# Will this change to a Trainium2 kernel pass its check?

The kernel runs 4 model parts in a row (eva02, gmlpl, whispd, pythia410) on the 8 cores of one Trainium2 chip. It is written with Tile and Bass and kept as a source tree under src/, which a build step joins into one file. The check builds it, runs it in the instruction-level simulator with the race detector on, and compares the outputs with a reference. The source before the change passes.

## The change

~~~diff
--- a/src/eva02/ffn.py
+++ b/src/eva02/ffn.py
@@ -6,12 +6,12 @@
 from src.eva02 import config as c
 class Gate:
     def __init__(self, env, s, p, k, w, pair_of, free=None):
-        self.env, self.s, self.p, self.w, self.pair_of, self.done = env, s, p, w, pair_of, {}
-        nc = env.nc
-        for i, pair in pair_of.items():
+        self.env, self.s, self.p, self.k, self.w, self.pair_of, self.done = env, s, p, k, w, pair_of, {}
+    def biases(self):
+        for pair in self.pair_of.values():
             for g in range(2):
-                nc.tensor.matmul(env.arena.pair(pair, c.FF)[:, g, :], lhsT=k.ones[:], rhs=p.bgu[:, g, :], start=True, stop=False)
-        s.keep(s.now("pe"), k.ones)
+                mm = self.env.nc.tensor.matmul(self.env.arena.pair(pair, c.FF)[:, g, :], lhsT=self.k.ones[:], rhs=self.p.bgu[:, g, :], start=True, stop=False)
+        self.s.keep(self.s.pe(mm), self.k.ones)
     def part(self, i, kt):
         nc, p, w = self.env.nc, self.p, self.w
         ps = self.env.arena.pair(self.pair_of[i], c.FF)
@@ -50,6 +50,7 @@
         self.env, self.p, self.k, self.w, self.pair, self.i = env, p, k, w, pair, w.n - 1
     def start(self, s):
         self.gate = Gate(self.env, s, self.p, self.k, self.w, {self.i: self.pair})
+        self.gate.biases()
         for kt in range(c.KT):
             self.gate.block(kt)
         prime(self.env, s, self.k, Act.Silu)
--- a/src/eva02/steps.py
+++ b/src/eva02/steps.py
@@ -79,10 +79,15 @@
     g = ffn.Gate(env, s, p, k, w, {i: pair_of[i] for i in slots})
     ready = None
     if 0 in slots:
-        ready = turn_slots(env, s, k, w.rows, w.ht, (4, 5, 6), p.cols2, "g_m", "b_m", (1, 3, 5), g.block, extra=extra)
+        def ahead():
+            g.biases()
+            if extra:
+                extra()
+        ready = turn_slots(env, s, k, w.rows, w.ht, (4, 5, 6), p.cols2, "g_m", "b_m", (1, 3, 5), g.block, extra=ahead)
         s.keep(ready[-3:], pairs[2], pairs[3])
         s.keep(ready, p.cols2.cols)
     else:
+        g.biases()
         for kt in range(c.KT):
             g.block(kt)
     for i in slots:
--- a/src/pythia410/attention.py
+++ b/src/pythia410/attention.py
@@ -53,17 +53,18 @@
     nc = env.nc
     ps = env.arena.bank(banks[0], 2 * c.B).rearrange("p (b h) -> p b h", h=2)
     new = env.arena.bank(banks[1], 2 * c.B)
+    wait(nc.tensor, new_ready)
+    t = s.pe(nc.tensor.matmul(new, lhsT=k.ones[:], rhs=p.pn[:], start=True, stop=True))
     wait(nc.tensor, ready)
     for b in range(c.B):
         part, at = divmod(b, c.SPLIT[0])
         mm = nc.tensor.matmul(ps[:, b, :], lhsT=p.vc[part][:, at, :], rhs=p.pt[:, b::c.B], start=True, stop=True)
-    wait(nc.tensor, new_ready)
-    t = s.pe(nc.tensor.matmul(new, lhsT=k.ones[:], rhs=p.pn[:], start=True, stop=True))
     wait(nc.vector, t)
     for h in range(2):
         rows = slice(64 * h, 64 * h + 64)
         u = s.dve(nc.vector.tensor_tensor(out=p.new[rows, :], in0=new[rows, h * c.B:(h + 1) * c.B], in1=p.vt[rows, :], op=Alu.mult))
-    wait(nc.vector, u)
+    t = s.pe(mm)
+    wait(nc.vector, t, u)
     for h in range(2):
         rows = slice(64 * h, 64 * h + 64)
         u = s.dve(nc.vector.tensor_tensor(out=p.mixt[rows, :], in0=ps[rows, :, h], in1=p.new[rows, :], op=Alu.add))
--- a/src/schedule.py
+++ b/src/schedule.py
@@ -40,8 +40,10 @@
     w.cols.clear(env)
     eload.first(env, e, stream)
     wload.mask(env, w)
+    wload.source(env, w, stream)
     eload.second(env, e, stream)
-    wload.source(env, w, stream)
+    wload.small(env, w, stream)
+    wload.attention_weights(env, w, stream)
     eva.project(env, k, e, pipe)
     Source(env, w, k, env.fill)
     eload.third(env, e, stream)
@@ -49,15 +51,16 @@
         eva.attend(env, pipe, 4, turn_over=True)
         m.scatter(ea.part[:], a=16)
     gload.win(env, g, stream, after=ea.land)
-    eva.columns(env, k, e.cols2, w.cols, warmers=5)
     k.select(env)
+    eva.attend(env, pipe, 1)
+    eva.columns(env, k, e.cols2, w.cols)
     with meet(env, "a", *[r[:] for r in ea.rows]) as m:
-        eva.attend(env, pipe, 3)
+        eva.attend(env, pipe, 2)
         eva.own_rows(env, k, e, pipe)
         for part in ea.xn:
             m.gather(part[:], SPREAD, a=16)
     gload.rows(env, g, stream, after=ea.rows[-1])
-    wload.attention_weights(env, w, stream)
+    gload.wout(env, g, stream)
     with meet(env, "b", eb.land[:]) as m:
         eva.attend(env, pipe)
         m.scatter(eb.part[:], a=16)
@@ -69,10 +72,10 @@
         eva.own_norm(env, k, e, "b", 2)
         m.gather(eb.xn[0][:], SPREAD, a=16)
     eva.pieces(env, 3, (7, 6, 0))
-    gload.wout(env, g, stream, after=eb.rows[0])
     with meet(env, "a", ea.land[:]) as m:
         eva.down(env, k, e, "a")
         m.scatter(ea.part[:], a=16)
+    wload.ffn_weights(env, w, stream, after=ea.land)
     eva.gate_and_seeds(env, k, e, 1)
     with meet(env, "a", *[r[:] for r in ga.rows], env.y0[0:2]) as m:
         eva.finish(env, k, e, "a", 1, OwnNorm(env, ga))
@@ -91,7 +94,6 @@
         m.gather(ga.st_rows[:], STATS)
     wenter.residual_rows(env, w)
     eva.store(env, ea)
-    wload.ffn_weights(env, w, stream)
     wload.output_weights(env, w, stream, "o", after=ga.st_all)
     pload.down(env, q, stream, 0)
     gmlp.project_main(env, k, g, "a")
@@ -130,17 +132,16 @@
         whisp.join(env, k, w, enter)
         m.gather(w.xn2[:], whisp.TO_ALL)
         m.gather(gb.st_rows[:], STATS)
-    with meet(env, "b", eb.land[:, 2:3, :]) as m:
-        m.scatter(eb.part[:, 2:3, :], a=16)
     pload.up(env, q, stream, after=w.xn)
     pload.values(env, q, stream, 1)
     pload.bias_rows(env, q, stream)
     gmlp.store(env, ga)
     eva.columns(env, k, q.cols)
     pythia.turn_keys(env, k, q, pcache.CHUNKS[:3], warmers=3)
-    with meet(env, "a", w.land[:, 0, :], w.y[:]) as m:
+    with meet(env, "a", w.land[:, 0, :], eb.land[:, 2:3, :], w.y[:]) as m:
         whisp.feed_forward(env, k, w, lambda s: pcache.clear(env, s, q))
         m.scatter(w.pd[:], whisp.TO_OWNERS, a=wc.OWN)
+        m.scatter(eb.part[:, 2:3, :], a=16)
         whisp.seed_finish(env, k, w)
         gmlp.norm_gate(env, k, g, "b")
         pythia.turn_keys(env, k, q, pcache.CHUNKS[3:], (4, 5), (0, 1, 2))
--- a/src/whispd/load.py
+++ b/src/whispd/load.py
@@ -6,8 +6,9 @@
     s = env.src
     stream.load(
         [(p.mem, p.mem[:], s("whispd_mem").rearrange("(i p) d -> p i d", p=128))],
-        [(p.wckv, p.wckv[:, :, i, :], by_k(env, n)) for i, n in enumerate(("ck", "cv"))],
-        p.cols.loads() + [(p.bv, p.bv[:, i, :], s("whispd_b_" + n).unsqueeze(0)) for i, n in enumerate(("v", "cv"))])
+        [(p.wckv, p.wckv[:, :, i, :], by_k(env, n)) for i, n in enumerate(("ck", "cv"))])
+def small(env, p, stream):
+    stream.load(p.cols.loads() + [(p.bv, p.bv[:, i, :], env.src("whispd_b_" + n).unsqueeze(0)) for i, n in enumerate(("v", "cv"))])
 def attention_weights(env, p, stream, after=None):
     s = env.src
     stream.load(
--- a/src/whispd/steps.py
+++ b/src/whispd/steps.py
@@ -57,7 +57,7 @@
         seed_rows(env, s, ps, [(k.ones[:, :c.OWN], p.brow[1]), (mine, p.hi), (mine, p.lo)])
         def beside():
             prime(env, s, k, Act.Gelu_apprx_tanh)
-            env.fill.put(s, 2, (7, 6))
+            env.fill.put(s, 1)
         u = cross_attention.weigh(env, s, p, 4, cross_attention.join(env, s, p, k, beside))
         ticks = back(env, s, ps, p.cmixt, p.wco, u)
         s.keep(ticks[-1], p.cmixt, p.wco, p.brow[1], p.hi, p.lo, k.own[c.OWN], k.ones)
~~~

## Review

The diff reorders loads, sections and one scatter in src/schedule.py, and matmuls in other files. From its hunks: what is the order of the opening phases in src/schedule.py, and which tiles does each meeting there name?

~~~text
$ cat -n src/schedule.py | sed -n '1,80p'
1	from concourse import mybir
2	from concourse.mybir import dt
3	from src.common.constants import Constants
4	from src.common.env import Env
5	from src.common.exchange import SPREAD, STATS, meet
6	from src.common.stream import Stream
7	from src.common.warm import Fill
8	from src.eva02 import config as ec
9	from src.eva02 import load as eload
10	from src.eva02 import steps as eva
11	from src.eva02.attention import Pipeline
12	from src.eva02.ffn import LastSlot, normalize
13	from src.eva02.pieces import Pieces as EvaPieces
14	from src.eva02.plan import Plan as EvaPlan
15	from src.gmlpl import config as gc
16	from src.gmlpl import load as gload
17	from src.gmlpl import steps as gmlp
18	from src.gmlpl.enter import OwnNorm
19	from src.gmlpl.output import own_rows
20	from src.gmlpl.pieces import Enter, Pieces as GmlpPieces
21	from src.gmlpl.plan import Plan as GmlpPlan
22	from src.pythia410 import cache as pcache
23	from src.pythia410 import config as pc
24	from src.pythia410 import load as pload
25	from src.pythia410 import steps as pythia
26	from src.pythia410.plan import Plan as PythiaPlan
27	from src.whispd import config as wc
28	from src.whispd import enter as wenter
29	from src.whispd import load as wload
30	from src.whispd import steps as whisp
31	from src.whispd.plan import Plan as WhispPlan
32	from src.whispd.source import Source
33	ZONES = (("const", 1792), ("front", 43520), ("main", 22528), ("wave_a", 33920), ("wave_b", 44288), ("side", 58496), ("link", 8192))
34	ORDERED = {mybir.EngineType.PE, mybir.EngineType.Activation, mybir.EngineType.DVE, mybir.EngineType.Pool}
35	TO_DRAM = "R (b a) d -> S b (R a) d"
36	def program(env, k, stream, e, g, w, q):
37	    ea, eb, ga, gb = e.w["a"], e.w["b"], g.w["a"], g.w["b"]
38	    pipe = Pipeline(env, e, k, 2)
39	    e.cols2.clear(env)
40	    w.cols.clear(env)
41	    eload.first(env, e, stream)
42	    wload.mask(env, w)
43	    eload.second(env, e, stream)
44	    wload.source(env, w, stream)
45	    eva.project(env, k, e, pipe)
46	    Source(env, w, k, env.fill)
47	    eload.third(env, e, stream)
48	    with meet(env, "a", ea.land[:]) as m:
49	        eva.attend(env, pipe, 4, turn_over=True)
50	        m.scatter(ea.part[:], a=16)
51	    gload.win(env, g, stream, after=ea.land)
52	    eva.columns(env, k, e.cols2, w.cols, warmers=5)
53	    k.select(env)
54	    with meet(env, "a", *[r[:] for r in ea.rows]) as m:
55	        eva.attend(env, pipe, 3)
56	        eva.own_rows(env, k, e, pipe)
57	        for part in ea.xn:
58	            m.gather(part[:], SPREAD, a=16)
59	    gload.rows(env, g, stream, after=ea.rows[-1])
60	    wload.attention_weights(env, w, stream)
61	    with meet(env, "b", eb.land[:]) as m:
62	        eva.attend(env, pipe)
63	        m.scatter(eb.part[:], a=16)
64	    with meet(env, "a", ea.st_all[:]) as m:
65	        eva.gate_and_sums(env, k, e, 2)
66	        m.gather(ea.st_rows[:], STATS)
67	    eva.low(env, e, "a")
68	    with meet(env, "b", eb.rows[0][:]) as m:
69	        eva.own_norm(env, k, e, "b", 2)
70	        m.gather(eb.xn[0][:], SPREAD, a=16)
71	    eva.pieces(env, 3, (7, 6, 0))
72	    gload.wout(env, g, stream, after=eb.rows[0])
73	    with meet(env, "a", ea.land[:]) as m:
74	        eva.down(env, k, e, "a")
75	        m.scatter(ea.part[:], a=16)
76	    eva.gate_and_seeds(env, k, e, 1)
77	    with meet(env, "a", *[r[:] for r in ga.rows], env.y0[0:2]) as m:
78	        eva.finish(env, k, e, "a", 1, OwnNorm(env, ga))
79	        for part in ga.xn:
80	            m.gather(part[:], SPREAD, a=16)
~~~

Lines 36 to 80 show the opening phases: weights for the attention load at line 60 after gload.rows, and eva.columns at line 52 runs before eva.attend(env, pipe, 3). From the later hunks: which meetings and writes stand around the scatter of eb.part that moves from meeting b to meeting a?

~~~text
$ cat -n src/schedule.py | sed -n '81,160p'
81	        m.gather(ea.out[:], TO_DRAM, a=16)
82	    last = LastSlot(env, e, k, eb, 0)
83	    with meet(env, "b", eb.st_all[:]) as m:
84	        eva.gate(env, k, e, "b", [1], (0, 2))
85	        eva.gate_last(env, last)
86	        gmlp.ahead(env, k, g)
87	        eva.finish_last(env, last)
88	        m.gather(eb.st_rows[:], STATS)
89	    with meet(env, "a", ga.st_all[:]) as m:
90	        gmlp.project_in(env, k, g, "a", main=False)
91	        m.gather(ga.st_rows[:], STATS)
92	    wenter.residual_rows(env, w)
93	    eva.store(env, ea)
94	    wload.ffn_weights(env, w, stream)
95	    wload.output_weights(env, w, stream, "o", after=ga.st_all)
96	    pload.down(env, q, stream, 0)
97	    gmlp.project_main(env, k, g, "a")
98	    eva.collect_hidden(env, k, e, "b")
99	    down = EvaPieces(env, e, k, eb)
100	    down.down(env.fill)
101	    with meet(env, "a", w.land[:, 0, :], ga.land[:], w.xb[:], env.y1[0:2], eb.land[:, 0:2, :], w.mg[:]) as m:
102	        gmlp.mix(env, k, g, lambda s: normalize(env, s, eb, None))
103	        m.scatter(g.part3[:], whisp.TO_OWNERS, a=wc.OWN)
104	        gmlp.partials(env, k, g)
105	        m.scatter(ga.part[:], a=16)
106	        whisp.enter_rows(env, k, w, g.bout, 1)
107	        m.gather(w.y1[:], whisp.TO_ALL)
108	        eva.pieces(env, 2, (7, 5))
109	        gmlp.finish(env, k, g, "a", ea.out, 1)
110	        m.gather(ga.out[:], TO_DRAM, a=16)
111	        whisp.self_norm(env, k, w)
112	        m.scatter(eb.part[:, 0:2, :], a=16)
113	        whisp.self_attend(env, k, w)
114	        pload.keys(env, q, stream, pcache.CHUNKS[:3], after=w.ht)
115	        m.gather(w.mix[:], STATS)
116	    down.rest(env.fill)
117	    enter = Enter(env, g, k, gb)
118	    with meet(env, "a", gb.rows[0][:], w.pays[:]) as m:
119	        norm = OwnNorm(env, gb)
120	        eva.finish(env, k, e, "b", 2, norm)
121	        whisp.cross_enter(env, k, w, lambda s: norm.apply(s, eb.out, None))
122	        m.gather(gb.xn[0][:], SPREAD, a=16)
123	        whisp.cross_attend(env, k, w)
124	        m.scatter(w.pay[:], "R (S a) n -> S a R n", a=wc.OWN)
125	    wload.output_weights(env, w, stream, "co", after=w.mixt)
126	    pload.keys(env, q, stream, pcache.CHUNKS[3:])
127	    pload.down(env, q, stream, 1)
128	    pload.attention_weights(env, q, stream, after=w.pays)
129	    with meet(env, "a", w.xn[:], gb.st_all[:]) as m:
130	        whisp.join(env, k, w, enter)
131	        m.gather(w.xn2[:], whisp.TO_ALL)
132	        m.gather(gb.st_rows[:], STATS)
133	    with meet(env, "b", eb.land[:, 2:3, :]) as m:
134	        m.scatter(eb.part[:, 2:3, :], a=16)
135	    pload.up(env, q, stream, after=w.xn)
136	    pload.values(env, q, stream, 1)
137	    pload.bias_rows(env, q, stream)
138	    gmlp.store(env, ga)
139	    eva.columns(env, k, q.cols)
140	    pythia.turn_keys(env, k, q, pcache.CHUNKS[:3], warmers=3)
141	    with meet(env, "a", w.land[:, 0, :], w.y[:]) as m:
142	        whisp.feed_forward(env, k, w, lambda s: pcache.clear(env, s, q))
143	        m.scatter(w.pd[:], whisp.TO_OWNERS, a=wc.OWN)
144	        whisp.seed_finish(env, k, w)
145	        gmlp.norm_gate(env, k, g, "b")
146	        pythia.turn_keys(env, k, q, pcache.CHUNKS[3:], (4, 5), (0, 1, 2))
147	        whisp.finish(env, k, w)
148	        m.gather(w.y2own[:], whisp.TO_ALL)
149	    pload.values(env, q, stream, 0, after=w.y)
150	    with meet(env, "b", env.y0[2:5]) as m:
151	        eva.finish_rest(env, k, e, 1)
152	        m.gather(eb.out[:], TO_DRAM, a=16)
153	    pcache.tables(env, q)
154	    GmlpPieces(env, g, k, gb).output(env.fill)
155	    eva.pieces(env, 3)
156	    with meet(env, "a", gb.land[:], q.land[:, 0, :], env.y1[2:4], q.y[:]) as m:
157	        pythia.tokens(env, k, q, w.y)
158	        eva.pieces(env, len(env.fill.left))
159	        m.scatter(gb.part[:], a=16)
160	        whisp.store(env, w)
~~~

The diff calls eva.attend and eva.columns in a new order and defers the bias matmuls in src/eva02/steps.py when 0 is in slots. From that hunk: what do attend and columns do, and which bank does columns take?

~~~text
$ cat -n src/eva02/steps.py | sed -n '1,80p'
1	from concourse.mybir import ActivationFunctionType as Act
2	from src.common import shared_stats
3	from src.common.rows import turn_slots
4	from src.common.section import Section, wait
5	from src.common.warm import prime, warm
6	from src.eva02 import config as c
7	from src.eva02 import ffn, front, own
8	def project(env, k, p, pipe):
9	    pairs, a = env.arena.pairs, env.arena
10	    w, wb = p.w["a"], p.w["b"]
11	    with Section(env, "eva_front") as s:
12	        warm(env, s, k, 12)
13	        tabs = front.Tables(env, s, p, k)
14	        normed = front.norm(env, s, p, {3: tabs.small})
15	        tabs.expand()
16	        ready = front.turn(env, s, p, k, normed, tabs)
17	        raw, qraw = front.keys_queries(env, s, p, w, ready)
18	        tabs.turn(ready)
19	        kr = front.Rotation(env, s, p, p.raw[:], p.kk[:], slice(0, c.TOKENS), a.pair(2, front.HALF), p.turnsin[0][:])
20	        qa = front.Rotation(env, s, p, w.raw[:], w.q[:], slice(0, 256), a.bank(3, 256), p.turnsin[1][:, :256])
21	        qb = front.Rotation(env, s, p, wb.raw[:], wb.q[:], slice(256, 640), a.bank(5, 384), p.turnsin[0][:, :384])
22	        qa.swap(qraw, ready)
23	        kr.swap(raw, ready)
24	        qbraw = front.queries(env, s, p, wb, 7, tabs.copied, None)
25	        kr.cosine(raw, tabs.done, on_pool=True)
26	        qa.cosine(qraw, tabs.done)
27	        qa.sine()
28	        kr.sine()
29	        qa.add()
30	        kr.add()
31	        pipe.use(s).begin([qa.done, kr.done], [raw, [qa.read, qraw]])
32	        qb.swap(qbraw, kr.read)
33	        vdone = front.values(env, s, p, [tabs.copied, qbraw], ready)
34	        qb.cosine(qbraw, tabs.done)
35	        qb.sine(kr.done)
36	        qb.add()
37	        s.keep(kr.done, p.raw, p.kk)
38	        s.keep(qa.done, w.raw, w.q)
39	        s.keep(qb.done, wb.raw, wb.q)
40	        s.keep(s.now("pe"), p.ht, p.wk, p.wq, p.wv, p.rot, k.ident)
41	        s.keep(vdone, p.v, pairs[3], pairs[4])
42	        s.keep(raw, pairs[0])
43	        s.keep([qa.read, qraw], pairs[1])
44	        s.keep([kr.read, qb.read], pairs[2])
45	        s.keep(qb.done, *p.turnsin, p.cos, p.sin, p.cols.cols)
46	        s.keep(vdone, p.cols.cols, p.bq8)
47	def columns(env, k, *sets, warmers=0):
48	    with Section(env, "columns") as s:
49	        for cols in sets:
50	            t = cols.turn(env, k.ident, s)
51	            s.keep(t, cols.cols, *env.arena.homes([cols.bank]))
52	        s.used[7] = t
53	        warm(env, s, k, warmers)
54	def pieces(env, n, banks=(7, 6)):
55	    if n:
56	        with Section(env, "pieces") as s:
57	            env.fill.put(s, n, banks)
58	def attend(env, pipe, rounds=None, turn_over=False):
59	    with Section(env, "eva_attend") as s:
60	        pipe.use(s)
61	        pipe.run(rounds) if rounds else pipe.finish()
62	        if turn_over:
63	            pipe.turn_over()
64	def own_rows(env, k, p, pipe):
65	    pair = pipe.take()[0]
66	    with Section(env, "eva_own_a") as s:
67	        own.seed_attention(env, s, p, k, p.w["a"], pair)
68	        ticks = own.sum_attention(env, s, k, p.w["a"], pair)
69	        own.norm_attention(env, s, k, p.w["a"], pair, ticks, pipe.use(s))
70	def own_norm(env, k, p, wave, pair):
71	    with Section(env, f"eva_own_{wave}") as s:
72	        own.norm_attention(env, s, k, p.w[wave], pair, [None, None])
73	def low(env, p, wave):
74	    with Section(env, f"eva_low_{wave}") as s:
75	        own.low(env, s, p.w[wave])
76	def gate_slots(env, s, k, p, w, slots, pair_of=(0, 1, 0), extra=None, beside=None):
77	    pairs = env.arena.pairs
78	    prime(env, s, k, Act.Silu)
79	    g = ffn.Gate(env, s, p, k, w, {i: pair_of[i] for i in slots})
80	    ready = None
~~~

Lines 50 to 52 of src/eva02/steps.py write each set to its cols.bank, keep the homes of that bank, and set s.used[7] before any warmers. The change puts this after one attend step. From eva.attend and pipe: which banks does Pipeline hold across sections, and how are they ordered with others?

~~~text
$ cat -n src/eva02/attention.py | sed -n '1,80p'
1	from concourse.mybir import AluOpType as Alu
2	from concourse.mybir import ActivationFunctionType as Act
3	from src.common.env import AX
4	from src.common.section import wait
5	from src.common.warm import warm
6	from src.eva02 import config as c
7	HALF = c.TOKENS // 2
8	class Pipeline:
9	    def __init__(self, env, p, k, warmers=0):
10	        self.env, self.nc, self.p, self.k = env, env.nc, p, k
11	        self.warmers = warmers
12	        self.units = [(p.w[w], i, h) for w, slots in c.WAVES.items() for i in range(len(slots)) for h in range(c.HEADS)]
13	        self.n = len(self.units)
14	        self.round, self.turn, self.pair_of, self.ahead = 0, 0, [], False
15	        self.rows, self.last = [], False
16	    def use(self, s):
17	        self.s = s
18	        self.scored, self.top, self.expd, self.normed, self.turned, self.copied, self.valued = ({} for _ in range(7))
19	        self.mixed, self.freed = {}, [None, None]
20	        return self
21	    def take(self):
22	        pair, self.turn = self.turn % 2, self.turn + 1
23	        return pair, self.freed[pair]
24	    def give(self, pair, tick):
25	        self.freed[pair] = tick
26	    def scores(self, u):
27	        w, slot, h = self.units[u]
28	        nc, p, rows = self.nc, self.p, slice(64 * h, 64 * h + 64)
29	        pair, free = self.take()
30	        self.pair_of.append(pair)
31	        ps = self.env.arena.pair(pair, HALF)
32	        wait(nc.tensor, free)
33	        for i in range(2):
34	            mm = nc.tensor.matmul(ps[:, i, :], lhsT=w.q[rows, slot * 128:(slot + 1) * 128], rhs=p.kk[rows, i * HALF:(i + 1) * HALF], start=True, stop=True)
35	        t = self.scored[u] = self.s.pe(mm)
36	        self.s.keep(t, w.q, p.kk, self.env.arena.pairs[pair])
37	    def maximum(self, u):
38	        nc, p, pair = self.nc, self.p, self.pair_of[u]
39	        wait(nc.vector, self.scored.get(u), self.expd.get(u - 2))
40	        t = self.top[u] = self.s.dve(nc.vector.tensor_reduce(out=p.neg[u % 2][:], in_=self.env.arena.pair(pair, HALF), axis=AX.XY, op=Alu.max, negate=True))
41	        self.s.keep(t, p.neg[u % 2], self.env.arena.pairs[pair])
42	    def exponential(self, u):
43	        nc, p, pair, i = self.nc, self.p, self.pair_of[u], u % 2
44	        wait(nc.scalar, self.top.get(u), self.turned.get(u - 2))
45	        t = self.expd[u] = self.s.act(nc.scalar.activation(out=p.p[i][:].rearrange("p (i n) -> p i n", i=2), in_=self.env.arena.pair(pair, HALF), func=Act.Exp, bias=p.neg[i][:], accum_out=p.sum[i][:]))
46	        self.give(pair, t)
47	        self.s.keep(t, p.neg[i], p.p[i], p.sum[i], self.env.arena.pairs[pair])
48	    def normalize(self, u):
49	        nc, p, i = self.nc, self.p, u % 2
50	        wait(nc.vector, self.expd.get(u))
51	        wait(nc.vector, self.s.dve(nc.vector.reciprocal(p.sum[i][:], p.sum[i][:])))
52	        t = self.normed[u] = self.s.dve(nc.vector.tensor_scalar(out=p.p[i][:], in0=p.p[i][:], scalar1=p.sum[i][:], scalar2=None, op0=Alu.mult))
53	        self.s.keep(t, p.p[i], p.sum[i])
54	    def transpose(self, u):
55	        nc, p = self.nc, self.p
56	        pt = self.env.arena.bank16(4 + u % 2, c.TOKENS)
57	        wait(nc.tensor, self.normed.get(u), self.copied.get(u - 2))
58	        for j in range(c.SLOTS):
59	            mm = nc.tensor.transpose(pt[:, j * 128:(j + 1) * 128], p.p[u % 2][:, j * 128:(j + 1) * 128], self.k.ident[:])
60	        t = self.turned[u] = self.s.pe(mm)
61	        self.s.keep(t, p.p[u % 2], self.k.ident, self.env.arena.pairs[2])
62	    def copy(self, u):
63	        nc, p, i = self.nc, self.p, u % 2
64	        pt = self.env.arena.bank16(4 + i, c.TOKENS)
65	        if u % 3 == 0 or self.env.fill.left:
66	            wait(nc.vector, self.turned.get(u), self.valued.get(u - 2))
67	            t = self.s.dve(nc.vector.tensor_copy(p.pt[i][:], pt))
68	        else:
69	            wait(nc.scalar, self.turned.get(u), self.valued.get(u - 2))
70	            t = self.s.act(nc.scalar.copy(p.pt[i][:], pt))
71	        self.copied[u] = t
72	        self.s.keep(t, p.pt[i], self.env.arena.pairs[2])
73	    def values(self, u):
74	        w, slot, h = self.units[u]
75	        nc, p, rows = self.nc, self.p, slice(64 * h, 64 * h + 64)
76	        mix = self.env.arena.bank(6, 128)
77	        wait(nc.tensor, self.copied.get(u), self.mixed.get(u // 2 - 1), self.s.used.get(6))
78	        for j in range(c.SLOTS):
79	            mm = nc.tensor.matmul(mix[rows, :], lhsT=p.v[:, j, rows], rhs=p.pt[u % 2][:, j * 128:(j + 1) * 128], start=j == 0, stop=j == c.SLOTS - 1)
80	        t = self.valued[u] = self.s.pe(mm)
~~~

Line 50 of src/eva02/steps.py calls cols.turn on sets whose bank decides the hazard with the pipeline. From that name: what does turn write and read in src/common/columns.py, and where is its bank chosen?

~~~text
$ cat -n src/common/columns.py | sed -n '1,50p'
1	from src.common.arena import BF16, F32
2	from src.common.section import wait
3	class Columns:
4	    def __init__(self, env, zone, prefix, bank, vectors):
5	        self.first, n, self.widths = {}, 0, {}
6	        for name, ap, width in vectors:
7	            self.first[name], self.widths[name] = n, width
8	            n += ap.shape[0] // width
9	        assert n <= 128
10	        self.rows = zone.take(f"{prefix}_rows", [n, 128], BF16)
11	        self.cols = zone.take(f"{prefix}_cols", [128, n], F32)
12	        self.n, self.bank, self.vectors = n, bank, vectors
13	    def clear(self, env):
14	        env.nc.vector.memset(self.rows[:], 0.0)
15	    def loads(self):
16	        out = []
17	        for name, ap, width in self.vectors:
18	            k, at = ap.shape[0] // width, self.first[name]
19	            out.append((self.rows, self.rows[at:at + k, :width], ap.rearrange("(k w) -> k w", w=width)))
20	        return out
21	    def turn_pe(self, env, ident, s):
22	        t = s.pe(env.nc.tensor.transpose(env.arena.bank16(self.bank, self.n), self.rows[:], ident[:self.n, :self.n]))
23	        s.keep(t, ident, self.rows)
24	        return t
25	    def turn_dve(self, env, s, turned):
26	        wait(env.nc.vector, turned)
27	        t = s.dve(env.nc.vector.tensor_copy(self.cols[:], env.arena.bank16(self.bank, self.n)))
28	        s.keep(t, self.cols)
29	        return t
30	    def turn(self, env, ident, s):
31	        return self.turn_dve(env, s, self.turn_pe(env, ident, s))
32	    def block(self, name, n):
33	        return self.cols[:, self.first[name]:self.first[name] + n]
34	    def __call__(self, name, j=0, rows=None):
35	        at = self.first[name] + j
36	        return self.cols[:rows or self.widths[name], at:at + 1]
~~~

src/eva02/steps.py uses env.arena: its pairs at line 9, bank at line 20 and homes at line 51. From that name: do arena.pair and arena.bank return fixed PSUM homes?

~~~text
$ cat -n src/common/arena.py | sed -n '1,60p'
1	from concourse import mybir
2	BF16, F32, U8 = mybir.dt.bfloat16, mybir.dt.float32, mybir.dt.uint8
3	WIDTH = {BF16: 2, F32: 4, U8: 1}
4	BASE = 16512
5	TOP = 229312
6	HOME = (0, 0, 1, 1, 2, 2, 3, 4)
7	class Zone:
8	    def __init__(self, nc, name, start, end):
9	        self.nc, self.name, self.start, self.end, self.at, self.high = nc, name, start, end, start, start
10	    def take(self, name, shape, dtype=BF16):
11	        size = WIDTH[dtype]
12	        for n in shape[1:]:
13	            size *= n
14	        size = (size + 31) // 32 * 32
15	        assert self.at + size <= self.end, f"zone {self.name}: {name} needs {size} bytes, {self.end - self.at} left"
16	        tensor = self.nc.alloc_sbuf_tensor_at(name, list(shape), dtype, offset=self.at)
17	        self.at += size
18	        self.high = max(self.high, self.at)
19	        return tensor
20	    def rewind(self, to=None):
21	        self.at = self.start if to is None else to
22	class Arena:
23	    def __init__(self, nc, zones):
24	        self.nc = nc
25	        assert nc.sbuf_base <= BASE
26	        self.slab = nc.alloc_sbuf_tensor("arena", [128, TOP - nc.sbuf_base], U8)
27	        at, self.zones = BASE, {}
28	        for name, size in zones:
29	            self.zones[name] = Zone(nc, name, at, at + size)
30	            at += size
31	        assert at <= TOP, f"zones reach {at - TOP} bytes past the end"
32	        self.pairs = [nc.alloc_psum_tensor(f"banks{i}", [128, 1 + (i < 3), 512], F32) for i in range(5)]
33	    def __getitem__(self, name):
34	        return self.zones[name]
35	    def homes(self, banks):
36	        return [self.pairs[i] for i in sorted({HOME[b] for b in banks})]
37	    def bank(self, i, n=512, rows=128):
38	        return self.pairs[HOME[i]][:rows, i % 2 if i < 6 else 0, :n]
39	    def bank16(self, i, n=1024, rows=128):
40	        return self.pairs[HOME[i]][:].bitcast(BF16)[:rows, i % 2 if i < 6 else 0, :n]
41	    def pair(self, i, n=512, rows=128):
42	        return self.pairs[i][:rows, :, :n]
~~~

Lines 26 to 48 put scores in pair 0 or 1 and free them at the exponential; arena.HOME puts bank 7 in pairs[4] and bank 6 in pairs[3]; columns.py writes cols.bank with no wait of its own. What results does Pipeline.run leave in PSUM at a section's end, and what does turn_over do?

~~~text
$ cat -n src/eva02/attention.py | sed -n '73,150p'
73	    def values(self, u):
74	        w, slot, h = self.units[u]
75	        nc, p, rows = self.nc, self.p, slice(64 * h, 64 * h + 64)
76	        mix = self.env.arena.bank(6, 128)
77	        wait(nc.tensor, self.copied.get(u), self.mixed.get(u // 2 - 1), self.s.used.get(6))
78	        for j in range(c.SLOTS):
79	            mm = nc.tensor.matmul(mix[rows, :], lhsT=p.v[:, j, rows], rhs=p.pt[u % 2][:, j * 128:(j + 1) * 128], start=j == 0, stop=j == c.SLOTS - 1)
80	        t = self.valued[u] = self.s.pe(mm)
81	        self.s.keep(t, p.v, p.pt[u % 2], self.env.arena.pairs[3])
82	        if h == 1:
83	            wait(nc.scalar, t)
84	            t = self.mixed[u // 2] = self.s.act(nc.scalar.activation(out=w.mixt[:, slot * 128:(slot + 1) * 128], in_=mix, func=Act.Identity, bias=p.cols("b_v")))
85	            self.s.keep(t, w.mixt, p.cols.cols, self.env.arena.pairs[3])
86	            for half in range(2):
87	                self.rows.append(lambda s, bank, half=half: self.out(s, bank, w, slot, half, u // 2))
88	            if w.name == "a" or self.last:
89	                self.urge_rows()
90	    def urge_rows(self):
91	        while self.rows:
92	            self.env.fill.urge(self.rows.pop(0))
93	    def out(self, s, bank, w, slot, half, i):
94	        nc, p, ps, cols = self.nc, self.p, self.env.arena.bank(bank), slice(half * 512, half * 512 + 512)
95	        wait(nc.tensor, self.mixed.get(i) if s is self.s else None)
96	        t = s.pe(nc.tensor.matmul(ps, lhsT=w.mixt[:, slot * 128:(slot + 1) * 128], rhs=p.wo[:, cols], start=True, stop=True))
97	        yield
98	        on_dve = bank % 2 == 0
99	        wait(nc.vector if on_dve else nc.scalar, t)
100	        u = s.dve(nc.vector.tensor_copy(w.part[:, slot, cols], ps)) if on_dve else s.act(nc.scalar.copy(w.part[:, slot, cols], ps))
101	        s.keep(t, w.mixt, p.wo)
102	        s.keep(u, w.part)
103	        return u
104	    def begin(self, ready, freed):
105	        self.freed = freed
106	        wait(self.nc.tensor, ready)
107	        for u in range(2):
108	            self.scores(u)
109	        for u in range(2):
110	            self.maximum(u)
111	            self.exponential(u)
112	        self.ahead = True
113	    def run(self, rounds):
114	        for _ in range(rounds):
115	            r = self.round
116	            if r + 1 < self.n and not self.ahead:
117	                self.maximum(r + 1)
118	                self.exponential(r + 1)
119	            self.round, self.ahead = r + 1, False
120	            if r + 2 < self.n:
121	                self.scores(r + 2)
122	            self.env.fill.put(self.s) or warm(self.env, self.s, self.k, self.warmers)
123	            if r < self.n:
124	                self.normalize(r)
125	                self.transpose(r)
126	            if 0 <= r - 1 < self.n:
127	                self.copy(r - 1)
128	                self.values(r - 1)
129	    def turn_over(self):
130	        r, self.round = self.round, self.round + 1
131	        self.env.fill.put(self.s)
132	        self.copy(r - 1)
133	        self.values(r - 1)
134	        self.maximum(r + 1)
135	        self.scores(r + 2)
136	        self.env.fill.put(self.s, 2, (7, 6))
137	        warm(self.env, self.s, self.k, 4)
138	        self.exponential(r + 1)
139	        self.normalize(r)
140	        self.transpose(r)
141	    def finish(self):
142	        self.last = True
143	        self.urge_rows()
144	        self.run(self.n + 1 - self.round)
145	        self.env.fill.put(self.s, len(self.env.fill.first), (7, 6, 1, 0))
~~~

columns.py takes the bank as an argument at line 4 and stores it at line 12, and e.cols2, w.cols, q.cols are turned in the diff. From that class: which bank does each Columns get, and who uses s.used?

~~~text
$ grep -rnE 'Columns\(|cols2|\.used\b|def (put|keep|load|wait|meet|scatter|gather)\b|zone\.rewind|rewind\(|wgu|\.wdn|w1\b|wup' src
src/gmlpl/plan.py:27:        self.cols = Columns(env, a["link"], "g", 6, vec)
src/gmlpl/plan.py:29:            a["wave_" + w].rewind()
src/schedule.py:39:    e.cols2.clear(env)
src/schedule.py:52:    eva.columns(env, k, e.cols2, w.cols, warmers=5)
src/common/warm.py:7:    wait(env.nc.tensor, s.used.get(BANK))
src/common/warm.py:24:    def put(self, s, n=1, banks=(BANK,), hold=False):
src/common/warm.py:30:            wait(self.env.nc.tensor, *(s.used.values() if needs else [s.used.get(bank)]))
src/common/warm.py:43:                s.used[held[0]] = stop.value
src/common/section.py:19:def wait(engine, *ticks):
src/common/section.py:29:        self.lines, self.kept, self.used, self.primed = env.lines, {}, {}, None
src/common/section.py:55:    def keep(self, ticks, *tensors):
src/common/arena.py:20:    def rewind(self, to=None):
src/common/stream.py:8:    def load(self, *groups, queue="sp", after=None):
src/common/exchange.py:13:    def gather(self, src, pattern, **sizes):
src/common/exchange.py:15:    def scatter(self, src, pattern=SCATTER, **sizes):
src/common/exchange.py:18:def meet(env, stream, *dsts):
src/whispd/plan.py:13:        self.wup = t("w_wup", [128, c.KT, c.FF])
src/whispd/plan.py:26:        a["side"].rewind(at)
src/whispd/plan.py:33:        a["side"].rewind(at)
src/whispd/plan.py:42:        self.cols = Columns(env, a["side"], "w", 7, vec)
src/whispd/plan.py:46:        zone.rewind(env.main_free)
src/whispd/plan.py:50:        zone.rewind(at)
src/whispd/plan.py:53:        zone.rewind(at)
src/whispd/plan.py:56:        zone.rewind(after)
src/whispd/plan.py:61:        zone.rewind(at)
src/whispd/plan.py:80:        zone.rewind(start)
src/whispd/plan.py:82:        zone.rewind(start)
src/whispd/plan.py:85:        zone.rewind(start)
src/whispd/plan.py:87:        zone.rewind(start)
src/whispd/ffn.py:11:            mm = nc.tensor.matmul(ps, lhsT=p.wup[:, kt, m * 128:(m + 1) * 128], rhs=p.ht[:, kt, :], start=kt == 0, stop=kt == c.KT - 1)
src/whispd/ffn.py:15:    s.keep(t, p.ht, p.wup)
src/whispd/load.py:18:    stream.load([(p.wup, p.wup[:], by_k(env, "up"))], [(p.wdown, p.wdown[:], by_k(env, "down"))], after=after)
src/pythia410/output.py:11:            mm = nc.tensor.matmul(ps[:, m, :], lhsT=p.wup[:, kt, m * 128:(m + 1) * 128], rhs=p.hm[:, kt, :], start=kt == 0, stop=kt == c.KT - 1)
src/pythia410/output.py:13:    s.keep(t, p.wup, p.hm)
src/pythia410/plan.py:9:        zone.rewind()
src/pythia410/plan.py:13:        zone.rewind(env.block_diagonal)
src/pythia410/plan.py:15:        a["front"].rewind()
src/pythia410/plan.py:19:        a["front"].rewind(env.gmlp_positions[0])
src/pythia410/plan.py:23:        zone.rewind()
src/pythia410/plan.py:33:        self.cols = Columns(env, zone, "p", 6, vec)
(65 lines in all)
~~~

The diff moves wload.attention_weights and wload.ffn_weights earlier and splits wload.source. From those names and the zones in src/schedule.py line 33: in which zones do the whispd tiles lie?

~~~text
$ grep -rnE 'take\(|\[\"(front|main|wave_a|wave_b|side|link|const)\"\]|\.at\b' src/whispd
src/whispd/plan.py:8:        t = a["side"].take
src/whispd/plan.py:11:        env.whisp_kept = a["side"].at
src/whispd/plan.py:15:        at = a["side"].at
src/whispd/plan.py:18:        env.whisp_source = at, a["side"].at
src/whispd/plan.py:23:        at = a["side"].at
src/whispd/plan.py:26:        a["side"].rewind(at)
src/whispd/plan.py:29:        at = env.whisp_outputs = a["side"].at
src/whispd/plan.py:32:        end = a["side"].at
src/whispd/plan.py:33:        a["side"].rewind(at)
src/whispd/plan.py:36:        assert a["side"].at == end
src/whispd/plan.py:42:        self.cols = Columns(env, a["side"], "w", 7, vec)
src/whispd/plan.py:45:        zone = env.arena["main"]
src/whispd/plan.py:48:        at = zone.at
src/whispd/plan.py:52:        after = zone.at
src/whispd/plan.py:58:        at = zone.at
src/whispd/plan.py:60:        env.whisp_y = at, zone.at
src/whispd/plan.py:78:        zone = env.arena["wave_a"]
~~~

The grep for Columns( was cut before src/eva02, but w.cols has bank 7. Pipeline.transpose puts unit u in bank 4 + u % 2; run copies it one round later, so one of banks 4 and 5 is live between attend sections. Which bank does e.cols2 take?

~~~text
$ grep -rnE 'Columns\(|HEADS *=|HEADS,|WAVES *=|SLOTS *=' src/eva02
src/eva02/config.py:2:SLOTS = len(ORDER)
src/eva02/config.py:6:HEADS = 2
src/eva02/config.py:13:WAVES = {"a": (0, 1), "b": (2, 3, 4)}
src/eva02/front.py:48:                dst = p.csx[:, i].rearrange("p s (h e two) -> p s h e two", h=c.HEADS, two=2)[:, :, :, :, two]
src/eva02/front.py:49:                src = p.cs[:, i].unsqueeze(2).to_broadcast([128, c.SLOTS, c.HEADS, 32])
src/eva02/plan.py:28:        self.cols2 = Columns(env, a["main"], "e2", 6, vec)
src/eva02/plan.py:44:        self.cols = Columns(env, a["main"], "e", 6, [(n, s("eva02_" + n), 128) for n in ("b_q", "b_k", "b_v")])
~~~

The earlier grep showed zone marks and rewinds of whispd in src/whispd/plan.py, from line 8 on, but not the tiles between them. From wload calls in the diff: which tiles overlap those whose loads now start earlier?

~~~text
$ cat -n src/whispd/plan.py | sed -n '1,62p'
1	from src.common.arena import F32
2	from src.common.columns import Columns
3	from src.common.norm import NormBuffers
4	from src.whispd import config as c
5	class Plan:
6	    def __init__(self, env, k):
7	        a, s = env.arena, env.src
8	        t = a["side"].take
9	        self.wckv = t("w_wckv", [128, c.KT, 2, c.COLS])
10	        self.wqkv = t("w_wqkv", [128, c.KT, 3, c.COLS])
11	        env.whisp_kept = a["side"].at
12	        self.wcq = t("w_wcq", [128, c.KT, c.COLS])
13	        self.wup = t("w_wup", [128, c.KT, c.FF])
14	        self.wdown = t("w_wdown", [128, c.FK, c.D])
15	        at = a["side"].at
16	        self.ckt = [t(f"w_ckt{g}", [n, c.SRC]) for g, (_, n) in enumerate(c.GROUPS)]
17	        self.cv = t("w_cv", [128, c.ST, c.COLS])
18	        env.whisp_source = at, a["side"].at
19	        self.bv = t("w_bv", [1, 2, c.COLS])
20	        self.brow = [t(f"w_brow{i}", [1, c.D]) for i in range(3)]
21	        self.mask = t("w_mask", [c.T, c.T])
22	        self.pay = t("w_pay", [c.T, c.PAY], F32)
23	        at = a["side"].at
24	        self.pd = t("w_pd", [c.T, c.D])
25	        self.y2own = t("w_y2own", [c.OWN, c.D])
26	        a["side"].rewind(at)
27	        self.hi = t("w_hi", [c.T, c.D])
28	        self.lo = t("w_lo", [c.T, c.D])
29	        at = env.whisp_outputs = a["side"].at
30	        self.mem = t("w_mem", [128, c.ST, c.D])
31	        self.memt = t("w_memt", [128, c.KT, c.SRC])
32	        end = a["side"].at
33	        a["side"].rewind(at)
34	        self.wo = t("w_wo", [128, c.KT, c.D])
35	        self.wco = t("w_wco", [128, c.KT, c.D])
36	        assert a["side"].at == end
37	        self.hid = t("w_hid", [128, c.FK, c.T])
38	        self.land = t("w_land", [c.T, 1, c.D])
39	        vec = [(n, s("whispd_" + n), 128) for n in ("g_a", "b_a", "g_c", "b_c", "g_m", "b_m", "b_up")]
40	        for n in ("b_q", "b_k", "b_cq", "b_ck"):
41	            vec += [(f"{n}{g}", env.ins["whispd_" + n][x:x + m], m) for g, (x, m) in enumerate(c.GROUPS)]
42	        self.cols = Columns(env, a["side"], "w", 7, vec)
43	        self.tokens(env, k)
44	    def tokens(self, env, k):
45	        zone = env.arena["main"]
46	        zone.rewind(env.main_free)
47	        t = zone.take
48	        at = zone.at
49	        self.mix = t("w_mix", [c.HALF, c.COLS])
50	        zone.rewind(at)
51	        self.pays = t("w_pays", [c.OWN, 8, c.PAY], F32)
52	        after = zone.at
53	        zone.rewind(at)
54	        self.x0 = t("w_x0", [c.OWN, c.D])
55	        self.y1 = t("w_y1", [c.OWN, c.D])
56	        zone.rewind(after)
57	        self.xn2 = t("w_xn2", [c.OWN, c.D])
58	        at = zone.at
59	        self.y = t("w_y", [c.T, c.D])
60	        env.whisp_y = at, zone.at
61	        zone.rewind(at)
62	        self.xb = t("w_xb", [c.T, c.D])
~~~

The sections read so far use s.keep, s.used and wait, which the earlier grep found in src/common/section.py lines 19 to 55. What does a Section order at its start and end, and does keep on a tensor protect values left across sections?

~~~text
$ cat -n src/common/section.py | sed -n '1,80p'
1	from collections import namedtuple
2	Tick = namedtuple("Tick", "line n")
3	class Line:
4	    def __init__(self, tc, name, step=1):
5	        self.sem, self.step, self.n = tc.alloc_semaphore(name), step, 0
6	    def mark(self, inst):
7	        inst.then_inc(self.sem, self.step)
8	        self.n += self.step
9	        return Tick(self, self.n)
10	    @property
11	    def now(self):
12	        return Tick(self, self.n)
13	def flat(ticks):
14	    for t in ticks:
15	        if isinstance(t, (list, tuple)) and not isinstance(t, Tick):
16	            yield from flat(t)
17	        elif t is not None:
18	            yield t
19	def wait(engine, *ticks):
20	    top = {}
21	    for t in flat(ticks):
22	        if t.n > top.get(t.line, 0):
23	            top[t.line] = t.n
24	    for line, n in top.items():
25	        engine.wait_ge(line.sem, n)
26	class Section:
27	    def __init__(self, env, name):
28	        self.env, self.name, self.done = env, name, {}
29	        self.lines, self.kept, self.used, self.primed = env.lines, {}, {}, None
30	    def __enter__(self):
31	        for line in self.lines.values():
32	            line.n = 0
33	        self.guard = self.env.tc.tile_critical(name=self.name, done=self.done)
34	        self.guard.__enter__()
35	        return self
36	    def __exit__(self, *error):
37	        if error[0] is None:
38	            self.env.fill.settle(self)
39	            for (_, line), (ap, n) in self.kept.items():
40	                self.done.setdefault((line.sem, n), []).append(ap)
41	            for line in self.lines.values():
42	                if line.n:
43	                    self.done.setdefault((line.sem, line.n), [])
44	        return self.guard.__exit__(*error)
45	    def pe(self, inst):
46	        return self.lines["pe"].mark(inst)
47	    def act(self, inst):
48	        return self.lines["act"].mark(inst)
49	    def dve(self, inst):
50	        return self.lines["dve"].mark(inst)
51	    def pool(self, inst):
52	        return self.lines["pool"].mark(inst)
53	    def now(self, name):
54	        return self.lines[name].now
55	    def keep(self, ticks, *tensors):
56	        for tick in flat([ticks]):
57	            for tensor in tensors:
58	                key = tensor.name, tick.line
59	                if tick.n > self.kept.get(key, (None, 0))[1]:
60	                    self.kept[key] = tensor[:], tick.n
~~~

src/eva02/plan.py line 28 gives e.cols2 bank 6, which is also the bank of Pipeline.values. Other results: mem and memt share bytes with wo and wco, not with wckv, wup or wdown (src/whispd/plan.py lines 9 to 36), and a keep hands a section's ticks to its done table and saves no contents. The question for the check: does a half mix in bank 6 get overwritten without a race or a refusal?

## Verdict

1. The change puts eva.columns after attend(1); before, it followed attend(4, turn_over=True).
2. run(4) takes rounds 0 to 3 and turn_over takes round 4 with values(3) (attention.py 113-133). Unit 3 has h=1, so line 84 copies bank 6 to mixt. Bank 6 held nothing live for the old columns.
3. attend(1) is round 5 and calls values(4). Unit 4 is wave b, slot 0, h=0: it fills rows 0 to 63 of bank 6, and line 82 leaves them until values(5) in the next attend section.
4. e.cols2 has bank 6 (eva02/plan.py 28). columns.py 22 transposes over all 128 rows there. values(5) then rewrites rows 64 to 127, and line 84 copies the overwritten rows 0 to 63 into wave b's mixt. Both sections keep pairs[3] (attention.py 81, steps.py 51), so the accesses are likely ordered and no race is reported; bfloat16 vectors read as float32 are likely finite. This risk weighs most and should fire.
5. Banks 4 and 5 and the score pairs are not touched: w.cols has bank 7, in pairs[4].
6. Open, not read: stream queue orders of the moved loads, the eb.part scatter in meeting a, the deferred gate biases, fill.put(s, 1), and the pythia matmul order with new_ready. None was seen to fail; each weighs less than step 4.

Forecast: wrong values.

## The check

~~~text
tile_stack_eva02_gmlpl_whispd_pythia410.py: 50 modules, 2749 lines
Relative error of output 0 in the simulator: 1.132e-01
Relative error of output 1 in the simulator: 1.255e-01
Relative error of output 2 in the simulator: 7.832e-03
Relative error of output 3 in the simulator: 8.294e-03
E   AssertionError: relative error 1.131992e-01 > 2e-2 in output 0
E   assert 0.11319916099034211 < 0.02
1 failed
~~~

## Finding the cause

The check printed errors of 0.113 in output 0 and 0.126 in output 1, with no race or refusal, as the half mix left in bank 6 would likely give. From the hunk at eva.columns in src/schedule.py: what lines stand around the new attend steps in the changed source?

~~~text
$ cat -n src/schedule.py | sed -n '44,80p'
44	    eload.second(env, e, stream)
45	    wload.small(env, w, stream)
46	    wload.attention_weights(env, w, stream)
47	    eva.project(env, k, e, pipe)
48	    Source(env, w, k, env.fill)
49	    eload.third(env, e, stream)
50	    with meet(env, "a", ea.land[:]) as m:
51	        eva.attend(env, pipe, 4, turn_over=True)
52	        m.scatter(ea.part[:], a=16)
53	    gload.win(env, g, stream, after=ea.land)
54	    k.select(env)
55	    eva.attend(env, pipe, 1)
56	    eva.columns(env, k, e.cols2, w.cols)
57	    with meet(env, "a", *[r[:] for r in ea.rows]) as m:
58	        eva.attend(env, pipe, 2)
59	        eva.own_rows(env, k, e, pipe)
60	        for part in ea.xn:
61	            m.gather(part[:], SPREAD, a=16)
62	    gload.rows(env, g, stream, after=ea.rows[-1])
63	    gload.wout(env, g, stream)
64	    with meet(env, "b", eb.land[:]) as m:
65	        eva.attend(env, pipe)
66	        m.scatter(eb.part[:], a=16)
67	    with meet(env, "a", ea.st_all[:]) as m:
68	        eva.gate_and_sums(env, k, e, 2)
69	        m.gather(ea.st_rows[:], STATS)
70	    eva.low(env, e, "a")
71	    with meet(env, "b", eb.rows[0][:]) as m:
72	        eva.own_norm(env, k, e, "b", 2)
73	        m.gather(eb.xn[0][:], SPREAD, a=16)
74	    eva.pieces(env, 3, (7, 6, 0))
75	    with meet(env, "a", ea.land[:]) as m:
76	        eva.down(env, k, e, "a")
77	        m.scatter(ea.part[:], a=16)
78	    wload.ffn_weights(env, w, stream, after=ea.land)
79	    eva.gate_and_seeds(env, k, e, 1)
80	    with meet(env, "a", *[r[:] for r in ga.rows], env.y0[0:2]) as m:
~~~

Moving the columns section between attend steps leaves the total at three steps. From src/eva02/steps.py line 50: where in src/eva02 is cols2 read, so that a later turn still precedes those reads?

~~~text
$ grep -rnE 'cols2|w\.cols|p\.cols\(' src/eva02
src/eva02/front.py:42:        self.bq8 = s.dve(nc.vector.tensor_scalar(out=p.bq8[:], in0=p.cols("b_q"), scalar1=0.125, scalar2=None, op0=Alu.mult))
src/eva02/front.py:108:    raw = s.act(nc.scalar.activation(out=p.raw[:].rearrange("p (h n) -> p h n", h=2), in_=ps, func=Act.Identity, bias=p.cols("b_k")))
src/eva02/front.py:110:    qraw = s.dve(nc.vector.tensor_scalar(out=w.raw[:], in0=pq, scalar1=p.cols("b_q"), scalar2=0.125, op0=Alu.add, op1=Alu.mult))
src/eva02/plan.py:28:        self.cols2 = Columns(env, a["main"], "e2", 6, vec)
src/eva02/steps.py:86:        ready = turn_slots(env, s, k, w.rows, w.ht, (4, 5, 6), p.cols2, "g_m", "b_m", (1, 3, 5), g.block, extra=ahead)
src/eva02/steps.py:88:        s.keep(ready, p.cols2.cols)
src/eva02/steps.py:132:            s.keep(s.now("act"), p.cols2.cols)
src/eva02/attention.py:84:            t = self.mixed[u // 2] = self.s.act(nc.scalar.activation(out=w.mixt[:, slot * 128:(slot + 1) * 128], in_=mix, func=Act.Identity, bias=p.cols("b_v")))
src/eva02/pieces.py:24:        u = s.act(nc.scalar.activation(out=w.hidt[:, j, :], in_=ps, func=Act.Identity, scale=p.cols2("g_hid", j), bias=p.cols2("b_hid", j)))
src/eva02/pieces.py:26:        s.keep(u, w.hidt, p.cols2.cols)
src/eva02/ffn.py:80:            ready.append(s.act(nc.scalar.activation(out=w.hidt[:, j, :], in_=ps, func=Act.Identity, scale=p.cols2("g_hid", j), bias=p.cols2("b_hid", j))))
src/eva02/ffn.py:83:            ready.append(s.dve(nc.vector.tensor_scalar(out=w.hidt[:, j, :], in0=ps, scalar1=p.cols2("g_hid", j), scalar2=p.cols2("b_hid", j), op0=Alu.mult, op1=Alu.add)))
src/eva02/load.py:14:    stream.load([(p.wo, p.wo[:], s("eva02_w_o"))], p.cols2.loads())
~~~

cols2 is read in src/eva02/steps.py, pieces.py and ffn.py, in gate and later work. w.cols is turned in the same section and Source is given env.fill, from which the attend steps put pieces. From schedule.py line 48: does a piece of Source read w.cols?

~~~text
$ grep -rnE . src/whispd/source.py
1:from concourse.mybir import ActivationFunctionType as Act
2:from src.common.section import wait
3:from src.whispd import config as c
4:class Source:
5:    def __init__(self, env, p, k, fill):
6:        self.env, self.nc, self.p, self.k = env, env.nc, p, k
7:        for kt in range(c.KT):
8:            fill.add(lambda s, bank, kt=kt: self.turn(s, bank, kt))
9:        for g, halves in ((0, (0,)), (0, (1,)), (1, (0, 1))):
10:            fill.add(lambda s, bank, g=g, halves=halves: self.keys(s, bank, g, halves), needs=halves == (0,))
11:        for i in range(c.ST):
12:            fill.add(lambda s, bank, i=i: self.values(s, bank, i))
13:    def turn(self, s, bank, kt):
14:        nc, p = self.nc, self.p
15:        ps = self.env.arena.bank16(bank, c.SRC)
16:        for i in range(c.ST):
17:            tr = nc.tensor.transpose(ps[:, i * 128:(i + 1) * 128], p.mem[:, i, kt * 128:(kt + 1) * 128], self.k.ident[:])
18:        t = s.pe(tr)
19:        yield
20:        wait(nc.scalar, t)
21:        u = s.act(nc.scalar.copy(p.memt[:, kt, :], ps))
22:        s.keep(t, p.mem, self.k.ident)
23:        s.keep(u, p.memt)
24:        return u
25:    def keys(self, s, bank, g, halves):
26:        nc, p, (x, m) = self.nc, self.p, c.GROUPS[g]
27:        ps = [self.env.arena.bank(bank, 384)[64 * i:64 * i + m] for i in range(len(halves))]
28:        for kt in range(c.KT):
29:            for i, h in enumerate(halves):
30:                mm = nc.tensor.matmul(ps[i], lhsT=p.wckv[:, kt, 0, x:x + m], rhs=p.memt[:, kt, h * 384:(h + 1) * 384], start=kt == 0, stop=kt == c.KT - 1)
31:        t = s.pe(mm)
32:        yield
33:        wait(nc.scalar, t)
34:        for i, h in enumerate(halves):
35:            u = s.act(nc.scalar.activation(out=p.ckt[g][:, h * 384:(h + 1) * 384], in_=ps[i], func=Act.Identity, bias=p.cols(f"b_ck{g}")))
36:        s.keep(t, p.wckv, p.memt)
37:        s.keep(u, p.ckt[g], p.cols.cols)
38:        return u
39:    def values(self, s, bank, i):
40:        nc, p = self.nc, self.p
(51 lines in all)
~~~

The pieces are put through env.fill, whose put stands in src/common/warm.py line 24. From Pipeline.run's fill.put: how many pieces go out per round, on which bank?

~~~text
$ cat -n src/common/warm.py | sed -n '1,80p'
1	from src.common.section import wait
2	BANK = 7
3	def warm(env, s, k, n):
4	    if not n:
5	        return None
6	    from_ident = k.ident[:].unsqueeze(1).to_broadcast([128, 4, 128])
7	    wait(env.nc.tensor, s.used.get(BANK))
8	    for _ in range(n):
9	        mm = env.nc.tensor.matmul(env.arena.bank(BANK), lhsT=k.ident[:], rhs=from_ident, start=True, stop=True)
10	    t = s.pe(mm)
11	    s.keep(t, k.ident, *env.arena.homes([BANK]))
12	    return t
13	def prime(env, s, k, func):
14	    wait(env.nc.scalar, s.primed)
15	    s.primed = s.act(env.nc.scalar.activation(out=k.prime[:], in_=k.ones[:, :1], func=func))
16	    s.keep(s.primed, k.prime, k.ones)
17	class Fill:
18	    def __init__(self, env):
19	        self.env, self.first, self.left, self.held = env, [], [], []
20	    def add(self, work, needs=False):
21	        self.left.append((work, needs))
22	    def urge(self, work):
23	        self.first.append((work, False))
24	    def put(self, s, n=1, banks=(BANK,), hold=False):
25	        found = bool(self.first or self.left)
26	        for i in range(min(n, len(self.first) + len(self.left))):
27	            bank = banks[i % len(banks)]
28	            work, needs = (self.first or self.left).pop(0)
29	            self.settle(s, None if needs else bank)
30	            wait(self.env.nc.tensor, *(s.used.values() if needs else [s.used.get(bank)]))
31	            body = work(s, bank)
32	            next(body)
33	            self.held.append((bank, body))
34	            if not hold:
35	                self.settle(s, bank)
36	        return found
37	    def settle(self, s, bank=None):
38	        for held in [h for h in self.held if bank in (None, h[0])]:
39	            self.held.remove(held)
40	            try:
41	                next(held[1])
42	            except StopIteration as stop:
43	                s.used[held[0]] = stop.value
44	                s.keep(stop.value, *self.env.arena.homes([held[0]]))
~~~

Source.keys (source.py line 35) does read p.cols, after KT turn pieces. Fill.put pops urged rows first; rounds 0 to 2 put three turn pieces, and round 3 and turn_over put the four urged rows of wave a. A second round before the columns puts a fifth turn piece: how large is KT in whispd?

~~~text
$ grep -rnE . src/whispd/config.py
1:ALL8 = ("core_a", "core_b", "hbm")
2:HEADS4 = ("core_b", "hbm")
3:D = 768
4:KT = D // 128
5:T = 96
6:HALF = 48
7:OWN = 12
8:HEADS = 3
9:HD = 64
10:COLS = HEADS * HD
11:GROUPS = ((0, 128), (128, 64))
12:SRC = 768
13:ST = SRC // 128
14:FF = 384
15:FK = FF // 128
16:PAY = COLS // 2 + 6
17:EPS = 1e-5
18:MASK = -1e30
19:ON_ACT = (4, 5)
20:SHARDS = {"whispd_w_up": (None, ALL8), "whispd_b_up": (ALL8,), "whispd_w_down": (ALL8, None), "whispd_mem": ("core_a", None)}
21:for _n in ("q", "k", "v", "cq", "ck", "cv"):
22:    SHARDS["whispd_w_" + _n] = (None, HEADS4)
23:    SHARDS["whispd_b_" + _n] = (HEADS4,)
24:def head_rows(h):
25:    return (0, 64 * h) if h < 2 else (1, 0)
~~~

KT is 6 (src/whispd/config.py lines 3 and 4), so three pieces before and two in attend(2) make five turn pieces, and keys, the first piece seen to read p.cols, is still ahead. The question for this run: does a column turn placed after values(5) bring all four outputs under the limit?

The check names a relative error of 0.113 in output 0; output 1 has 0.126, and outputs 2 and 3 are near 0.008. run(4) and turn_over take rounds 0 to 4 (src/eva02/attention.py lines 113 to 141), so the new eva.attend(env, pipe, 1) at src/schedule.py line 55 is round 5. It ends with values(4), head 0 of wave b's first slot, in rows 0 to 63 of bank 6. Line 84 copies the bank only after head 1. The new place of eva.columns, line 56, then transposes e.cols2 over all 128 rows of bank 6 (src/common/columns.py line 22, src/eva02/plan.py line 28). values(5) rewrites rows 64 to 127, and mixt takes the column vectors in rows 0 to 63 as attention output. A keep on a PSUM home saves no contents.

~~~diff
--- a/src/schedule.py
+++ b/src/schedule.py
@@ -52,10 +52,10 @@
         m.scatter(ea.part[:], a=16)
     gload.win(env, g, stream, after=ea.land)
     k.select(env)
-    eva.attend(env, pipe, 1)
+    eva.attend(env, pipe, 2)
     eva.columns(env, k, e.cols2, w.cols)
     with meet(env, "a", *[r[:] for r in ea.rows]) as m:
-        eva.attend(env, pipe, 2)
+        eva.attend(env, pipe, 1)
         eva.own_rows(env, k, e, pipe)
         for part in ea.xn:
             m.gather(part[:], SPREAD, a=16)
~~~

The kernel should pass. Rounds 5 and 6 finish values(4) and values(5) and the copy to mixt before the columns take bank 6, and the three rounds before own_rows remain. Outputs 0 and 1 should fall below the limit of 2e-2; outputs 2 and 3 should stay near 0.008.

~~~text
tile_stack_eva02_gmlpl_whispd_pythia410.py: 50 modules, 2749 lines
Relative error of output 0 in the simulator: 5.331e-03
Relative error of output 1 in the simulator: 6.434e-03
Relative error of output 2 in the simulator: 7.832e-03
Relative error of output 3 in the simulator: 8.294e-03
1 passed
~~~

The fix was run again with one part left out at a time (lines of the changed kernel):
- src/schedule.py:55: needed; without it: E   concourse.bass_interp.WorkerFailure: Worker process crashed during simulation: 1 (exit code 1), 2 (exit code 1), 3 (exit code 1), 4 (exit code 1), 5 (exit code 1), 6 (exit code 1), 7 (exit code 1)
- src/schedule.py:58: needed; without it: E   IndexError: list index out of range

## Why

In the changed src/schedule.py, eva.attend(env, pipe, 1) ends after values(4), an h=0 half in rows 0 to 63 of bank 6, which is copied to mixt only after values(5), where h is 1 (src/eva02/attention.py, lines 73 to 84). The next section, eva.columns, transposes e.cols2 over the first n columns of all 128 rows of that bank, so the copy takes column data in part of rows 0 to 63. Outputs 0 and 1 had errors 0.113 and 0.126. With two rounds before eva.columns and one after, they had 5.3e-3 and 6.4e-3, and the check passed; no run prints the bank itself. In these runs the columns turn in bank 6 held after an h=1 unit's values and failed between the two halves.

Read before the verdict: src/schedule.py:1-80, src/schedule.py:81-160, src/eva02/steps.py:1-80, src/eva02/attention.py:1-80, src/common/columns.py:1-50, src/common/arena.py:1-60, src/eva02/attention.py:73-150, src/whispd/plan.py:1-62, src/common/section.py:1-80.
